# Will this change to a Trainium2 kernel pass its check?

The kernel runs 3 model parts in a row (gemma270, modernb, openelm) on the 8 cores of one Trainium2 chip. It is written with Tile and Bass and kept as a source tree under src/, which a build step joins into one file. The check builds it, runs it in the instruction-level simulator with the race detector on, and compares the outputs with a reference. The source before the change passes.

## The change

~~~diff
--- a/src/common/core.py
+++ b/src/common/core.py
@@ -18,6 +18,8 @@
             self.nc.vector.memset(self.tile("eps")[:, at : at + 1], value)
         at = self.columns[value]
         return self.tile("eps")[:, at : at + 1]
+    def gain_block(self, first, tiles, n):
+        return self.tile("gains")[:, first : first + tiles].unsqueeze(2).to_broadcast([128, tiles, n])
     def gain(self, row):
         return self.tile("gains")[:, row : row + 1]
 
--- a/src/common/norms.py
+++ b/src/common/norms.py
@@ -4,12 +4,16 @@
     for k in range(tiles):
         done = core.nc.tensor.matmul(out, ones[:], src[:, k, :], start=k == 0, stop=k == tiles - 1)
     return done
-def rstd(core, sums, n, eps, tag="rstd", bufs=2, out=None):
+def rstd(core, sums, n, eps, tag="rstd", bufs=2, out=None, plus=None):
     parts, size = sums.shape
     log = core.tmp("rstd_ln", [P, size], F32, bufs)
     if out is None:
         out = core.tmp(tag, [P, size], F32, bufs)
-    core.act(log[0:parts], sums, ACT.Ln, bias=core.eps(n * eps)[0:parts])
+    if plus is None:
+        core.act(log[0:parts], sums, ACT.Ln, bias=core.eps(n * eps)[0:parts])
+    else:
+        core.nc.vector.tensor_tensor(log[0:parts], sums, plus[:], ALU.add)
+        core.act(log[0:parts], log[0:parts], ACT.Ln)
     core.act(out[0:parts], log[0:parts], ACT.Exp, scale=-0.5)
     return out
 def squares(core, src, shape, tag="sq"):
--- a/src/common/stream.py
+++ b/src/common/stream.py
@@ -1,6 +1,6 @@
 from src.common.order import as_written
 RING = 6
-ROW = 256
+ROW = 512
 class Stream:
     def __init__(self, core):
         self.core = core
--- a/src/gemma270/ffn.py
+++ b/src/gemma270/ffn.py
@@ -1,12 +1,14 @@
-from src.common.hw import ACT, ALU, BF16, P
+from src.common.hw import ACT, ALU, BF16, F32, P
 from src.common.matmul import cols, project
-from src.gemma270.config import DIM_TILES, HIDDEN_BANKS, HIDDEN_TILES
-from src.gemma270.project import output_bank
+from src.gemma270.config import DIM_TILES, G_M2, HIDDEN_BANKS, HIDDEN_TILES
+from src.gemma270.project import add_normed, output_bank
 class Ffn:
     def __init__(self, core, i, g):
         self.core, self.i, self.g = core, i, g
         self.acc, self.sums = output_bank(core, g)
         self.last = None
+    def add(self):
+        add_normed(self.core, self.g, self.acc, self.sums, G_M2 + 5 * self.i, self.core.tile(f"g{self.i}.eps2{self.g.tag}"))
     def down(self, f):
         core, s, n = self.core, f"g{self.i}.", self.g.size
         hid, w = core.tile(s + "hid" + self.g.tag), core.stream[f"{s}w_down{f // 4}"]
@@ -15,15 +17,17 @@
             self.last = core.nc.tensor.matmul(self.acc[:, o, :], w[:, f % 4, cols(o)], hid[:, f, :], start=start, stop=stop, skip_group_check=True)
     def run(self, first, last):
         core, s, n, step = self.core, f"g{self.i}.", self.g.size, self.g.hidden_step
-        h, hid = core.tile(s + "h2" + self.g.tag), core.tile(s + "hid" + self.g.tag)
+        h, hid, r = (core.tile(s + t + self.g.tag) for t in ("h2", "hid", "r2"))
         for t in range(first, last, step):
             ps = core.arena.bank(HIDDEN_BANKS[t // step % 2], [step * 2 * n])[:, 0 : step * 2 * n].rearrange("p (f j n) -> p f j n", f=step, j=2)
             for f in range(step):
                 c, at = (t + f) // 4, cols((t + f) % 4)
                 project(core, ps[:, f, 0, :], core.stream[f"{s}w_gate{c}"], at, h, DIM_TILES)
                 project(core, ps[:, f, 1, :], core.stream[f"{s}w_up{c}"], at, h, DIM_TILES)
-            a = core.tmp("act", [P, step, n], BF16, 2)
-            core.act(a[:], ps[:, :, 0, :], ACT.Gelu_apprx_tanh)
+            a = core.tmp("act", [P, step, n], BF16)
+            gate = core.tmp("gate", [P, step, n], F32)
+            core.nc.vector.tensor_tensor(gate[:], ps[:, :, 0, :], r[:].unsqueeze(1).to_broadcast([P, step, n]), ALU.mult)
+            core.act(a[:], gate[:], ACT.Gelu_apprx_tanh)
             core.nc.vector.tensor_tensor(hid[:, t : t + step, :], a[:], ps[:, :, 1, :], ALU.mult)
             for f in range(t - step, t):
                 if f >= 0:
--- a/src/gemma270/plan.py
+++ b/src/gemma270/plan.py
@@ -3,7 +3,7 @@
 from src.common.stream import rows_of
 from src.gemma270.config import A, DIM_TILES, GROUPS, HIDDEN_TILES, LAYERS, TOKENS
 STAGES = ["g0.preA", "g0.preB", "g0.attA", "g0.outA", "g0.ffnA", "g0.attB", "g0.postA", "g1.preA", "g0.outB", "g0.ffnB"]
-STAGES += ["g1.attA", "g1.outA", "g1.preB", "g1.ffnA", "g1.attB", "g1.postA", "g1.outB", "g1.ffnB", "g1.postB"]
+STAGES += ["g1.attA", "g1.preB", "g1.outA", "g1.ffnA", "g1.attB", "g1.postA", "g1.outB", "g1.ffnB", "g1.postB"]
 def buffers():
     n = TOKENS
     b = [
@@ -35,6 +35,8 @@
                 Buf(s + "vals" + t, [g.key_tiles, 256], BF16, s + "pre" + t, s + "attB"),
                 Buf(s + "mix" + t, [2, 4, m], BF16, s + "att" + t, s + "out" + t),
                 Buf(s + "h2" + t, [DIM_TILES, m], BF16, s + "out" + t, s + end),
+                Buf(s + "r2" + t, [m], F32, s + "out" + t, s + end),
+                Buf(s + "eps2" + t, [m], F32, s + "out" + t, f"g{i}.postA" if g is A else "g1.postB" if i else "g1.preB"),
                 Buf(s + "hid" + t, [HIDDEN_TILES, m], BF16, s + "ffn" + t, s + end),
             ]
     return b
--- a/src/gemma270/project.py
+++ b/src/gemma270/project.py
@@ -8,14 +8,16 @@
     bank = core.arena.bank(g.out_bank, [DIM_TILES * n])
     own = g.sum_bank == g.out_bank
     return view(bank, DIM_TILES, n), bank[:, DIM_TILES * n : (DIM_TILES + 1) * n] if own else None
-def add_normed(core, g, ps, sums, first_gain):
+def add_normed(core, g, ps, sums, first_gain, plus=None):
     n, x, v = g.size, core.tile("g.x" + g.tag), core.nc.vector
-    sums = core.arena.bank(g.sum_bank, [n]) if sums is None else sums
-    r = norms.rms(core, sums, ps, DIM_TILES, n, DIM, EPS)
-    z = core.tmp("work_a", [P, DIM_TILES, n], F32)
-    v.tensor_tensor(z[:], ps, r[:].unsqueeze(1).to_broadcast([P, DIM_TILES, n]), ALU.mult)
-    for k in range(DIM_TILES):
-        v.scalar_tensor_tensor(x[:, k, :], z[:, k, :], core.gain(first_gain + k), x[:, k, :], ALU.mult, ALU.add)
+    shape = [P, DIM_TILES, n]
+    sums = core.arena.bank(g.sum_bank, [n])[:, 0:n] if sums is None else sums
+    norms.column_sums(core, sums, norms.squares(core, ps, [DIM_TILES, n]), DIM_TILES)
+    z = core.tmp("work_a", shape, F32)
+    v.tensor_tensor(z[:], ps, core.gain_block(first_gain, DIM_TILES, n), ALU.mult)
+    r = norms.rstd(core, sums, DIM, EPS, plus=plus)
+    v.tensor_tensor(z[:], z[:], r[:].unsqueeze(1).to_broadcast(shape), ALU.mult)
+    v.tensor_tensor(x[:], x[:], z[:], ALU.add)
 def project_out(core, i, g):
     s, n = f"g{i}.", g.size
     m, w = core.tile(s + "mix" + g.tag), core.stream[s + "w_o"]
@@ -23,7 +25,10 @@
     for o in range(DIM_TILES):
         chain(core, ps[:, o, :], [(w[:, 2 * a + e, cols(o)], m[:, e, a, :]) for a in range(4) for e in range(2)])
     add_normed(core, g, ps, sums, G_A2 + 5 * i)
-    x = core.tile("g.x" + g.tag)
-    r = norms.rms(core, core.arena.bank(g.sum_bank, [n]), x[:], DIM_TILES, n, DIM, EPS)
-    norms.scale_columns(core, core.tile(s + "h2" + g.tag), x, lambda t: core.gain(G_M + 5 * i + t), r, DIM_TILES)
+    x, h, r, plus = (core.tile(t + g.tag) for t in ("g.x", s + "h2", s + "r2", s + "eps2"))
+    core.nc.vector.tensor_tensor(h[:], x[:], core.gain_block(G_M + 5 * i, DIM_TILES, n), ALU.mult)
+    sums = core.arena.bank(g.sum_bank, [n])[:, 0:n]
+    norms.column_sums(core, sums, norms.squares(core, x[:], [DIM_TILES, n]), DIM_TILES)
+    norms.rstd(core, sums, DIM, EPS, out=r)
+    core.nc.vector.tensor_scalar(plus[:], sums, DIM * EPS, (DIM * EPS) ** 2, ALU.mult, ALU.add)
 
--- a/src/openelm/attend.py
+++ b/src/openelm/attend.py
@@ -1,7 +1,7 @@
 from src.common import softmax
 from src.common.arena import view
 from src.common.hw import ACT, ALU, BF16, F32, P
-from src.openelm.cache import couple, parts
+from src.openelm.cache import parts
 from src.openelm.config import COUPLES, KEY_PARTS, PAST, ROWS, SEQS, SLOTS
 def rows_of(tile, n, j=None):
     t = tile[:, j, :] if j is not None else tile[:]
@@ -31,13 +31,13 @@
     nc.scalar.copy(pt_new[:], new[0:SEQS, 0:ROWS])
     mix(core, pt, pt_new)
 def mix(core, pt, pt_new):
-    nc, past, v = core.nc, core.stream["o.v_past"], core.tile("o.v")
+    nc, vals, v = core.nc, core.tile("o.vals"), core.tile("o.v")
     ps = view(core.arena.bank(3, [COUPLES * 8]), COUPLES, 8)
     for n in range(COUPLES):
         k = parts(n)
         out = ps[0:k, n, 0 : 4 if n == 4 else 8]
         for j in range(SLOTS):
-            nc.tensor.matmul(out, couple(past, n, j), rows_of(pt, n, j), start=j == 0, stop=False)
+            nc.tensor.matmul(out, vals[:, n, j, 0:k], rows_of(pt, n, j), start=j == 0, stop=False)
         new = v[:, 0:128] if n < 3 else v[:, 128 : 128 + k]
         nc.tensor.matmul(out, new, rows_of(pt_new, n), start=False, stop=True)
     x, y = core.tile("o.mix_x"), core.tile("o.mix_y")
--- a/src/openelm/cache.py
+++ b/src/openelm/cache.py
@@ -1,15 +1,20 @@
 from src.common.arena import view
 from src.common.hw import BF16
 from src.openelm.config import COUPLES, KEY_PARTS, PAST, SLOTS
-def couple(tile, n, j):
-    return tile[:, n, j, 0 : parts(n)]
+PAIRS = [((c, 0), (c, 1)) for c in range(3)] + [((0, 2), (1, 2)), ((2, 2),)]
 def parts(n):
-    return 64 if n == 4 else 128
-def key_columns(core):
+    return 64 * len(PAIRS[n])
+def key_columns(core, n):
     nc, past, keys = core.nc, core.stream["o.k_past"], core.tile("o.keys")
-    for n in range(COUPLES):
-        ps = view(core.arena.bank(7, [1024], BF16), SLOTS, KEY_PARTS)
+    ps = view(core.arena.bank(7, [1024], BF16), SLOTS, KEY_PARTS)
+    for half, (c, k) in enumerate(PAIRS[n]):
         for j in range(SLOTS):
-            nc.tensor.transpose(ps[0 : parts(n), j, :], couple(past, n, j), core.tile("ident")[0:KEY_PARTS, 0:KEY_PARTS])
-        nc.vector.tensor_copy(keys[0 : parts(n), n, 0:PAST], ps[0 : parts(n)].rearrange("p j f -> p (j f)"))
+            out = ps[64 * half : 64 * half + 64, j, :]
+            nc.tensor.transpose(out, past[:, c, k, 64 * j : 64 * j + 64], core.tile("ident")[0:KEY_PARTS, 0:KEY_PARTS])
+    nc.vector.tensor_copy(keys[0 : parts(n), n, 0:PAST], ps[0 : parts(n)].rearrange("p j f -> p (j f)"))
+def value_rows(core):
+    past, vals = core.stream["o.v_past"], core.tile("o.vals")
+    for n, pairs in enumerate(PAIRS):
+        for half, (c, k) in enumerate(pairs):
+            core.nc.gpsimd.tensor_copy(vals[:, n, :, 64 * half : 64 * half + 64], past[:, c, k, :].rearrange("p (j e) -> p j e", j=SLOTS))
 
--- a/src/openelm/plan.py
+++ b/src/openelm/plan.py
@@ -6,6 +6,7 @@
 def buffers():
     return [
         Buf("o.keys", [COUPLES, PAST + 1], BF16, "o.cache", "o.att"),
+        Buf("o.vals", [COUPLES, 8, 128], BF16, "m.ffn", "o.att", parts=120),
         Buf("o.x", [6, SEQS], F32, "o.qkv", "o.out"),
         Buf("o.h", [DIM_TILES, SEQS], BF16, "o.qkv", "o.qkv"),
         Buf("o.qk", [8, SEQS], BF16, "o.qkv", "o.att"),
@@ -27,15 +28,8 @@
         Buf("o.y_rows", [1536], BF16, "end", "end", parts=ALL_SEQS),
     ]
 def cache(core):
-    loads = []
-    for n in ("k_past", "v_past"):
-        own = tokens.own(core, core.ins[f"openelm_{n}"].rearrange("(c r) k (p j) e -> r p c k j e", r=8, j=8))
-        low, high = slice(0, 64), slice(64, 128)
-        rows = slice(0, 120)
-        pieces = [((rows, c, slice(0, 8), half), own[:, c, k]) for c in range(3) for k, half in ((0, low), (1, high))]
-        pieces += [((rows, n, slice(0, 8), half), own[:, c, 2]) for c, n, half in ((0, 3, low), (1, 3, high), (2, 4, low))]
-        loads.append((f"o.{n}", pieces, [5, 8, 128], 120))
-    return loads
+    own = lambda n: tokens.own(core, core.ins[f"openelm_{n}"].rearrange("(c r) k (p j) e -> r p c k (j e)", r=8, j=8))
+    return [(f"o.{n}", own(n), [3, 3, 512], 120) for n in ("k_past", "v_past")]
 def weights(ins):
     w = lambda name: ins[f"openelm_{name}"][:, :]
     heads = w("w_o").rearrange("(k g e) n -> k e g n", k=3, g=4)
--- a/src/schedule.py
+++ b/src/schedule.py
@@ -47,10 +47,11 @@
 def late_loads(core):
     rows = g_config.late_gains(core.ins) + m_config.gain_rows(core.ins) + o_config.gain_rows(core.ins)
     return [(core.tile("gain_rows2"), consts.gain_pieces(18, rows)), m_load.loads(core), consts.table_load(core)]
-def late(core):
+def late_gains(core):
     consts.gain_columns(core, core.tile("gain_rows2"), 18, 88)
     root = 640.0**0.5
     scale_gains(core, [(g_config.G_A2, 30, root, root), (m_config.G_A, 24, 768.0**0.5, 0.0), (o_config.G_M, 12, 1536.0**0.5, 0.0), (o_config.G_KN, 1, 8.0, 0.0)])
+def late_tables(core):
     consts.unpack_tables(core)
     m_load.to_columns(core)
     m_load.mask(core)
@@ -70,23 +71,27 @@
     with behind(core, turned, sent):
         g_load.mask(core)
     with behind(core, *last, sent):
-        late(core)
+        late_gains(core)
     ffn_b = None
     for i in range(2):
+        if i:
+            ffn_b.add()
         with behind(core, *([ffn_b.last] if i else [])):
             g_attend.attend(core, i, A)
+        if i:
+            g_qkv.keys_values(core, i, B)
         g_project.project_out(core, i, A)
         if i:
-            g_project.add_normed(core, B, ffn_b.acc, ffn_b.sums, g_config.G_M2 + 5 * (i - 1))
-            g_qkv.keys_values(core, i, B)
             g_qkv.queries(core, i, B)
         split = 0 if i else 8
         ffn_a = Ffn(core, i, A).run(0, split or 16)
-        with behind(core, *([ffn_a.last] if ffn_a.last else [])):
+        with behind(core, ffn_a.last):
+            if i == 0:
+                late_tables(core)
             g_attend.attend(core, i, B)
         if split:
             ffn_a.run(split, 16)
-        g_project.add_normed(core, A, ffn_a.acc, ffn_a.sums, g_config.G_M2 + 5 * i)
+        ffn_a.add()
         if i == 0:
             g_qkv.tables(core, 1)
             g_qkv.keys_values(core, 1, A)
@@ -95,7 +100,7 @@
             g_output.finish(core, A)
         g_project.project_out(core, i, B)
         ffn_b = Ffn(core, i, B).run(0, 16)
-    g_project.add_normed(core, B, ffn_b.acc, ffn_b.sums, g_config.G_M2 + 5)
+    ffn_b.add()
     g_output.finish(core, B)
     g_output.send(core, A, (4, 5))
     g_output.store(core, A)
@@ -106,15 +111,18 @@
     core.stream = Stream(core)
     begin(core)
     gemma(core)
-    o_cache.key_columns(core)
+    for n in range(5):
+        o_cache.key_columns(core, n)
+    weights = o_plan.weights(core.ins)
+    core.stream.run([*o_plan.cache(core)[1:], *weights[:1]])
     m_qkv.qkv(core)
-    weights = o_plan.weights(core.ins)
     core.stream.hold(core.tile("m.keys"), core.tile("m.vals"))
-    core.stream.run([*o_plan.cache(core)[1:], *weights])
+    core.stream.run(weights[1:])
     m_attend.attend(core)
     g_output.send(core, B, (0, 1))
     m_project.project_out(core)
     m_ffn.ffn(core)
+    o_cache.value_rows(core)
     o_qkv.take(core)
     o_qkv.qkv(core)
     m_output.send(core)
~~~

## Review

The diff doubles ROW from 256 to 512 in src/common/stream.py and splits the stream.run of o_plan.cache(core)[1:] and the OpenELM weights in src/schedule.py into two. What do ROW and RING do to a load, and what do Stream.run and Stream.hold do about order and reuse?

~~~text
$ cat -n src/common/stream.py | sed -n '1,80p'
1	from src.common.order import as_written
2	RING = 6
3	ROW = 256
4	class Stream:
5	    def __init__(self, core):
6	        self.core = core
7	        self.tiles = {}
8	        self.sems = [core.tc.alloc_semaphore(f"load{i}") for i in range(RING)]
9	        self.count = 0
10	        self.held = []
11	    def into(self, tile, pieces):
12	        nc = self.core.nc
13	        pieces = [cut for place, src in pieces for cut in short_rows(tile[place], src)]
14	        sem = self.sems[self.count % RING]
15	        self.count += 1
16	        with self.core.tc.tile_critical(name=f"load{self.count}", done={(sem, 16 * len(pieces)): [tile]}):
17	            if self.held:
18	                nc.sync.keepalive_nop([nc.sync.lower_ap(t[:]) for t in self.held])
19	                self.held = []
20	            for dst, src in pieces:
21	                nc.sync.dma_start(out=dst, in_=src).then_inc(sem, 16)
22	    def load(self, name, source, shape, parts=128):
23	        t = self.core.arena.chunk(name, shape, parts=parts)
24	        self.into(t, source if isinstance(source, list) else [((slice(0, parts),), source)])
25	        self.tiles[name] = t
26	    def run(self, loads):
27	        with as_written(self.core, "SP"):
28	            for x in loads:
29	                self.into(*x) if len(x) == 2 else self.load(*x)
30	    def hold(self, *tiles):
31	        self.held += tiles
32	    def __getitem__(self, name):
33	        return self.tiles[name]
34	def short_rows(dst, src):
35	    n = src.shape[-1]
36	    if n < 2 * ROW:
37	        return [(dst, src)]
38	    at = lambda t, c: t[(*[slice(None)] * (len(t.shape) - 1), slice(c, min(c + ROW, n)))]
39	    return [(at(dst, c), at(src, c)) for c in range(0, n, ROW)]
40	def rows_of(ap, tiles):
41	    return ap.rearrange("(k p) n -> p k n", k=tiles)
~~~

Stream rows: short_rows cuts only when the last dimension reaches 2*ROW (line 36), Stream.load takes memory from core.arena.chunk (line 23), and held tiles are touched by the first load after hold (lines 17-19). Following arena.chunk and arena.bank: where do chunks, Buf tiles and banks lie, and what orders one user after another?

~~~text
$ cat -n src/common/arena.py | sed -n '1,80p'
1	from src.common.hw import BANK_BYTES, BANK_F32, BF16, F32, P, width
2	SBUF_BYTES = 207 * 1024
3	SCRATCH_BYTES = 29 * 1024
4	class Buf:
5	    def __init__(self, name, shape, dtype, first, last, parts=P):
6	        self.name, self.shape, self.dtype, self.first, self.last, self.parts = name, list(shape), dtype, first, last, parts
7	        size = width(dtype)
8	        for n in shape:
9	            size *= n
10	        self.bytes = -(-size // 32) * 32
11	        self.offset = None
12	def lay_out(bufs, stages):
13	    order = {s: i for i, s in enumerate(stages)}
14	    top, done = 0, []
15	    for b in sorted(bufs, key=lambda b: -b.bytes):
16	        lo, hi = order[b.first], order[b.last]
17	        assert lo <= hi, b.name
18	        near = sorted((d for d in done if order[d.first] <= hi and order[d.last] >= lo), key=lambda d: d.offset)
19	        at = 0
20	        for d in near:
21	            if at + b.bytes <= d.offset:
22	                break
23	            at = max(at, d.offset + d.bytes)
24	        b.offset = at
25	        done.append(b)
26	        top = max(top, at + b.bytes)
27	    return top
28	class Arena:
29	    def __init__(self, tc, stack, bufs, stages):
30	        self.bufs = {b.name: b for b in bufs}
31	        assert len(self.bufs) == len(bufs)
32	        self.fixed = lay_out(bufs, stages)
33	        self.ring_bytes = (SBUF_BYTES - SCRATCH_BYTES - self.fixed) // 64 * 64
34	        print("bytes: fixed", self.fixed, "ring", self.ring_bytes)
35	        assert self.ring_bytes > 0
36	        self.sbuf = stack.enter_context(tc.sbuf_pool(name="arena", bufs=1))
37	        self.psum = stack.enter_context(tc.psum_pool(name="banks", bufs=1))
38	        self.at = 0
39	        self.count = 0
40	        self.tiles = {}
41	    def tile(self, name):
42	        if name not in self.tiles:
43	            b = self.bufs[name]
44	            self.tiles[name] = self.sbuf.tile([b.parts, *b.shape], b.dtype, name=f"a_{b.name}", tag=f"a_{b.name}", offset=b.offset)
45	        return self.tiles[name]
46	    def chunk(self, name, shape, dtype=BF16, parts=P):
47	        size = width(dtype)
48	        for n in shape:
49	            size *= n
50	        size = -(-size // 64) * 64
51	        if self.at + size > self.ring_bytes:
52	            self.at = 0
53	        at, self.at = self.at, self.at + size
54	        return self.sbuf.tile([parts, *shape], dtype, name=f"w_{name}", tag=f"w_{name}", offset=self.fixed + at)
55	    def bank(self, first, shape, dtype=F32, parts=P):
56	        size = width(dtype)
57	        for n in shape:
58	            size *= n
59	        banks = -(-size // BANK_BYTES)
60	        assert first + banks <= 8
61	        self.count += 1
62	        whole = self.psum.tile([P, banks * BANK_F32 * 4 // width(dtype)], dtype, name=f"b{first}_{self.count}", tag=f"b{first}_{self.count}", offset=first * BANK_BYTES)
63	        return whole
64	def view(tile, *dims, parts=P, start=0):
65	    n = 1
66	    for d in dims:
67	        n *= d
68	    flat = tile[0:parts, start : start + n]
69	    if len(dims) == 1:
70	        return flat
71	    names = "abcd"[: len(dims)]
72	    return flat.rearrange(f"p ({' '.join(names)}) -> p {' '.join(names)}", **dict(zip(names, dims)))
~~~

Arena.lay_out lets two Bufs share bytes when their stage ranges do not meet (lines 18-24), and tiles are made at first use (lines 41-45), so where stage order departs from code order, tiles whose uses interleave may be given the same bytes. The diff swaps g1.preB and g1.outA in STAGES, yet keeps queries of B after project_out of A. Which Bufs in src/gemma270/plan.py end in g1.preB, and which begin in g1.outA?

~~~text
$ cat -n src/gemma270/plan.py | sed -n '1,60p'
1	from src.common.arena import Buf
2	from src.common.hw import BF16, F32, I32
3	from src.common.stream import rows_of
4	from src.gemma270.config import A, DIM_TILES, GROUPS, HIDDEN_TILES, LAYERS, TOKENS
5	STAGES = ["g0.preA", "g0.preB", "g0.attA", "g0.outA", "g0.ffnA", "g0.attB", "g0.postA", "g1.preA", "g0.outB", "g0.ffnB"]
6	STAGES += ["g1.attA", "g1.outA", "g1.preB", "g1.ffnA", "g1.attB", "g1.postA", "g1.outB", "g1.ffnB", "g1.postB"]
7	def buffers():
8	    n = TOKENS
9	    b = [
10	        Buf("g.x_rows", [2, 640], BF16, "load", "load", parts=80),
11	        Buf("g.turn_rows", [2, 2, 128], BF16, "load", "load", parts=80),
12	        Buf("g.cos", [n], F32, "load", "g1.preA"),
13	        Buf("g.sin", [n], F32, "load", "g1.preA"),
14	        Buf("g.key_pos", [256], I32, "g0.preB", "g0.preB"),
15	        Buf("g.mask", [256], BF16, "g0.preB", "g1.attB"),
16	        Buf("g.y", [DIM_TILES, n], BF16, "g1.postA", "m.out"),
17	    ]
18	    for g in GROUPS:
19	        b.append(Buf("g.x" + g.tag, [DIM_TILES, g.size], F32, "load", "g1.post" + g.tag))
20	        b.append(Buf("g.y_rows" + g.tag, [2, 640], BF16, "g1.postA", "m.out", parts=g.size // 2))
21	    for i in range(LAYERS):
22	        for kind in ("qc", "qs", "kc", "ks"):
23	            b.append(Buf(f"g{i}.{kind}", [2, n], F32, f"g{i}.preA" if i == 0 else "g0.ffnA", f"g{i}.preB"))
24	        for g in GROUPS:
25	            s, t, m = f"g{i}.", g.tag, g.size
26	            end = "attB" if g is A else "ffnB"
27	            b += [
28	                Buf(s + "h" + t, [DIM_TILES, m], BF16, s + "pre" + t, s + "pre" + t),
29	                Buf(s + "k" + t, [2, m], BF16, s + "pre" + t, s + "att" + t),
30	                Buf(s + "v" + t, [256], BF16, s + "pre" + t, s + "att" + t, parts=m),
31	                Buf(s + "q" + t, [2, g.blocks, 4, 32], BF16, s + "pre" + t, s + "att" + t),
32	                Buf(s + "qsq" + t, [2, g.blocks, 4, 32], BF16, s + "pre" + t, s + "att" + t),
33	                Buf(s + "rq" + t, [g.blocks], F32, s + "att" + t, s + "att" + t),
34	                Buf(s + "keys" + t, [8, 2, m], BF16, s + "pre" + t, s + "attB"),
35	                Buf(s + "vals" + t, [g.key_tiles, 256], BF16, s + "pre" + t, s + "attB"),
36	                Buf(s + "mix" + t, [2, 4, m], BF16, s + "att" + t, s + "out" + t),
37	                Buf(s + "h2" + t, [DIM_TILES, m], BF16, s + "out" + t, s + end),
38	                Buf(s + "hid" + t, [HIDDEN_TILES, m], BF16, s + "ffn" + t, s + end),
39	            ]
40	    return b
41	def weights(ins, i):
42	    w = lambda name: ins[f"gemma270_{name}"][i]
43	    s = f"g{i}."
44	    loads = [
45	        (s + "w_k", rows_of(w("w_k"), 5), [5, 256]),
46	        (s + "w_v", rows_of(w("w_v"), 5), [5, 256]),
47	        (s + "w_q", rows_of(w("w_q"), 5), [5, 1024]),
48	        (s + "w_o", rows_of(w("w_o"), 8), [8, 640]),
49	    ]
50	    for c in range(4):
51	        cols = slice(512 * c, 512 * c + 512)
52	        loads.append((f"{s}w_gate{c}", rows_of(w("w_gate")[:, cols], 5), [5, 512]))
53	        loads.append((f"{s}w_up{c}", rows_of(w("w_up")[:, cols], 5), [5, 512]))
54	        loads.append((f"{s}w_down{c}", rows_of(w("w_down")[cols, :], 4), [4, 640]))
55	    return loads
~~~

g1.hB lives in g1.preB alone (line 28); g1.qc, g1.qs, g1.kc, g1.ks end in g1.preB (lines 22-23); g1.h2A begins in g1.outA (line 37), as do the diff's r2A and eps2A. Continuing from the diff's hunks in src/schedule.py: what is the stage list, the code order of each call, and the order lock that behind imposes?

~~~text
$ cat -n src/schedule.py | sed -n '1,80p'
1	from src.common import consts, core as core_module
2	from src.common.arena import Arena, Buf
3	from src.common.hw import BF16, F32
4	from src.common.order import as_written, behind
5	from src.common.stream import Stream
6	from src.gemma270 import attend as g_attend, config as g_config, load as g_load, output as g_output, plan as g_plan, project as g_project, qkv as g_qkv
7	from src.gemma270.config import A, B
8	from src.gemma270.ffn import Ffn
9	from src.modernb import attend as m_attend, config as m_config, ffn as m_ffn, load as m_load, output as m_output, plan as m_plan, project as m_project, qkv as m_qkv
10	from src.openelm import attend as o_attend, cache as o_cache, config as o_config, ffn as o_ffn, output as o_output, plan as o_plan, project as o_project, qkv as o_qkv
11	STAGES = ["load"] + g_plan.STAGES[:2] + ["late"] + g_plan.STAGES[2:]
12	STAGES += ["o.cache", "m.qkv", "m.att", "m.out", "m.ffn", "o.qkv", "o.att", "o.out", "o.ffn", "end"]
13	def buffers():
14	    shared = [
15	        Buf("tables", [132], F32, "load", "late"),
16	        Buf("gain_rows", [128], BF16, "load", "load", parts=18),
17	        Buf("gain_rows2", [128], BF16, "load", "late", parts=70),
18	        Buf("gains", [88], F32, "load", "end"),
19	        Buf("ident", [128], BF16, "load", "end"),
20	        Buf("ones", [128], BF16, "load", "end"),
21	        Buf("head_ones", [128], BF16, "load", "end"),
22	        Buf("turn", [128], BF16, "late", "end"),
23	        Buf("owner", [4], BF16, "late", "end"),
24	        Buf("where", [2], F32, "load", "late"),
25	        Buf("eps", [8], F32, "load", "end"),
26	    ]
27	    return shared + g_plan.buffers() + m_plan.buffers() + o_plan.buffers()
28	def scale_gains(core, parts):
29	    g = core.tile("gains")
30	    for first, count, scale, shift in parts:
31	        consts.affine(core, g[:, first : first + count], g[:, first : first + count], scale, shift)
32	def begin(core):
33	    core.act.want("Exp")
34	    consts.make(core)
35	    x, turn = g_load.loads(core)
36	    gains = core.tile("gain_rows")
37	    for place, src in consts.gain_pieces(0, g_config.early_gains(core.ins)):
38	        core.nc.scalar.dma_start(out=gains[place], in_=src)
39	    consts.where(core)
40	    weights = g_plan.weights(core.ins, 0)
41	    core.stream.run([x, weights[0], turn, *weights[1:4], *late_loads(core)])
42	    g_load.x_to_columns(core)
43	    consts.gain_columns(core, gains, 0, 18)
44	    root = 640.0**0.5
45	    scale_gains(core, [(g_config.G_A, 10, root, root), (g_config.G_KN, 4, 16.0, 0.0)])
46	    g_load.turns_to_columns(core)
47	def late_loads(core):
48	    rows = g_config.late_gains(core.ins) + m_config.gain_rows(core.ins) + o_config.gain_rows(core.ins)
49	    return [(core.tile("gain_rows2"), consts.gain_pieces(18, rows)), m_load.loads(core), consts.table_load(core)]
50	def late(core):
51	    consts.gain_columns(core, core.tile("gain_rows2"), 18, 88)
52	    root = 640.0**0.5
53	    scale_gains(core, [(g_config.G_A2, 30, root, root), (m_config.G_A, 24, 768.0**0.5, 0.0), (o_config.G_M, 12, 1536.0**0.5, 0.0), (o_config.G_KN, 1, 8.0, 0.0)])
54	    consts.unpack_tables(core)
55	    m_load.to_columns(core)
56	    m_load.mask(core)
57	def gemma(core):
58	    keys, _ = o_plan.cache(core)
59	    first, rest = g_plan.weights(core.ins, 0)[4:6], g_plan.weights(core.ins, 0)[6:]
60	    g_qkv.tables(core, 0, "k", on_act=True)
61	    g_qkv.keys_values(core, 0, A)
62	    core.stream.run(first)
63	    core.stream.hold(core.tile("g0.keysA"), core.tile("g0.valsA"))
64	    core.stream.run([*rest, *g_plan.weights(core.ins, 1), keys, *m_plan.weights(core.ins)])
65	    sent, matmul = g_qkv.keys_values(core, 0, B)
66	    g_qkv.tables(core, 0, "q", on_act=True)
67	    with behind(core, matmul), as_written(core, "PE"):
68	        _, turned = g_qkv.queries(core, 0, A)
69	        last = g_qkv.queries(core, 0, B)
70	    with behind(core, turned, sent):
71	        g_load.mask(core)
72	    with behind(core, *last, sent):
73	        late(core)
74	    ffn_b = None
75	    for i in range(2):
76	        with behind(core, *([ffn_b.last] if i else [])):
77	            g_attend.attend(core, i, A)
78	        g_project.project_out(core, i, A)
79	        if i:
80	            g_project.add_normed(core, B, ffn_b.acc, ffn_b.sums, g_config.G_M2 + 5 * (i - 1))
~~~

late runs unpack_tables, m_load.to_columns and m_load.mask before attention (lines 50-56, 72-73); the diff's late_tables runs them after ffn_a.run, yet tables and where end in stage late (lines 15, 24). The import of m_plan (line 9) leads on: which Bufs in src/modernb/plan.py end in late, and with what sizes?

~~~text
$ cat -n src/modernb/plan.py | sed -n '1,60p'
1	from src.common.arena import Buf
2	from src.common.hw import BF16, F32, I32
3	from src.common.stream import rows_of
4	from src.modernb.config import DIM_TILES, HIDDEN_TILES, TOKENS
5	def buffers():
6	    n = TOKENS
7	    return [
8	        Buf("m.turn_rows", [2, 4, 32], BF16, "late", "late", parts=n),
9	        Buf("m.turn_raw", [2, 32], BF16, "load", "late", parts=n),
10	        Buf("m.cos", [n], F32, "late", "m.qkv"),
11	        Buf("m.sin", [n], F32, "late", "m.qkv"),
12	        Buf("m.key_pos", [512], I32, "late", "late"),
13	        Buf("m.gap", [512], F32, "late", "late"),
14	        Buf("m.mask", [512], BF16, "late", "m.att"),
15	        Buf("m.x", [DIM_TILES, n], F32, "m.qkv", "m.ffn"),
16	        Buf("m.xb", [DIM_TILES, n], BF16, "m.qkv", "m.ffn"),
17	        Buf("m.h", [DIM_TILES, n], BF16, "m.qkv", "m.qkv"),
18	        Buf("m.k", [DIM_TILES, n], BF16, "m.qkv", "m.att"),
19	        Buf("m.v", [768], BF16, "m.qkv", "m.att", parts=n),
20	        Buf("m.q", [DIM_TILES, 2, n], BF16, "m.qkv", "m.att"),
21	        Buf("m.keys", [8, DIM_TILES, n], BF16, "m.qkv", "m.att"),
22	        Buf("m.vals", [4, 768], BF16, "m.qkv", "m.att"),
23	        Buf("m.mix", [DIM_TILES, n], BF16, "m.att", "m.out"),
24	        Buf("m.h2", [DIM_TILES, n], BF16, "m.out", "m.ffn"),
25	        Buf("m.hid", [HIDDEN_TILES, n], BF16, "m.ffn", "m.ffn"),
26	        Buf("m.y", [DIM_TILES, n], BF16, "m.ffn", "end"),
27	        Buf("m.y_rows", [768], BF16, "m.ffn", "end", parts=n),
28	    ]
29	def weights(ins):
30	    w = lambda name: ins[f"modernb_{name}"][:, :]
31	    return [
32	        ("m.w_k", rows_of(w("w_k"), 6), [6, 768]),
33	        ("m.w_v", rows_of(w("w_v"), 6), [6, 768]),
34	        ("m.w_q", rows_of(w("w_q"), 6), [6, 768]),
35	        ("m.w_o", rows_of(w("w_o"), 6), [6, 768]),
36	        ("m.w_gate", rows_of(w("w_gate"), 6), [6, 1152]),
37	        ("m.w_up", rows_of(w("w_up"), 6), [6, 1152]),
38	        ("m.w_down", rows_of(w("w_down"), 9), [9, 768]),
39	    ]
~~~

m.turn_rows, m.turn_raw, m.key_pos and m.gap end in late (lines 8-13), so in the changed order some tiles of g0.attA to g0.ffnA are made before them or before their last use. Whether bytes meet depends on sizes in these Buf lists: what are TOKENS, DIM_TILES, HIDDEN_TILES and each group's size, blocks and key_tiles?

~~~text
$ grep -rnE '^(TOKENS|DIM_TILES|HIDDEN_TILES|GROUPS|ALL_SEQS|SEQS|COUPLES|PAST|SLOTS|ROWS|KEY_PARTS|LAYERS|HIDDEN_BANKS|A|B)\b.* = |^[A-Z_]+, .* = |self\.[a-z_, .]*(blocks|key_tiles|hidden_step|sum_bank|size).* = |Group\(|def (blocks|key_tiles|hidden_step)' src
src/modernb/config.py:1:TOKENS = 64
src/modernb/config.py:3:DIM_TILES = 6
src/modernb/config.py:5:HIDDEN_TILES = 9
src/modernb/config.py:9:G_A, G_M = 48, 54
src/common/transpose.py:2:def blocks(core, out, srcs, rows):
src/common/hw.py:3:ACT, ALU, AX = mybir.ActivationFunctionType, mybir.AluOpType, mybir.AxisListType
src/gemma270/config.py:1:LAYERS = 2
src/gemma270/config.py:2:DIM_TILES = 5
src/gemma270/config.py:6:HIDDEN_TILES = 16
src/gemma270/config.py:8:TOKENS = 160
src/gemma270/config.py:11:        self.tag, self.first, self.size = tag, first, size
src/gemma270/config.py:13:        self.blocks = size // 32
src/gemma270/config.py:15:        self.key_tiles = size // 16
src/gemma270/config.py:16:        self.hidden_step = hidden_step
src/gemma270/config.py:18:        self.out_bank, self.sum_bank = banks["out"], banks["sums"]
src/gemma270/config.py:19:A = Group("A", 0, 64, 4, scores=(4, 5), turn=(0, 7), mix=6, out=3, sums=3)
src/gemma270/config.py:20:B = Group("B", 64, 96, 2, scores=(4, 5, 6, 7), turn=(0, 1), mix=2, out=2, sums=1)
src/gemma270/config.py:21:GROUPS = (A, B)
src/gemma270/config.py:22:HIDDEN_BANKS = (0, 1)
src/gemma270/config.py:23:KEY_BANK, VALUE_BANK, QUERY_BANKS = 4, 5, (6, 7)
src/gemma270/config.py:24:G_A, G_QN, G_KN, G_A2, G_M, G_M2 = 0, 10, 14, 18, 28, 38
src/openelm/config.py:1:SEQS = 3
src/openelm/config.py:3:DIM_TILES = 12
src/openelm/config.py:7:PAST = 960
src/openelm/config.py:8:SLOTS = 8
src/openelm/config.py:9:KEY_PARTS = 120
src/openelm/config.py:10:COUPLES = 5
src/openelm/config.py:11:ROWS = 36
src/openelm/config.py:13:ALL_SEQS = 24
src/openelm/config.py:14:G_A, G_M, G_QN, G_KN, COS, SIN = 60, 72, 84, 85, 86, 87
~~~

Sizes: group A is 64 wide, B 96, HIDDEN_TILES 16, gemma TOKENS 160. lay_out over the printed Bufs gives m.key_pos offset 10240 (after keysB 3072, valsB 3072, keysA 2048, valsA 2048), the same as g0.hidA. Following self.sbuf.tile with an offset (arena.py line 44): where does the library release or overlap-check such a tile?

~~~text
$ grep -rnE 'overlap|released|def release|def tile\(|deadlock' lib/concourse
(library or docs, not printed)
~~~

That list showed deadlock reports in lib/concourse/tile_scheduler.py lines 95-191 and a pool tile method in tile_rust.pyi line 111, but no body deciding it. Following sbuf.tile's offset argument into docs/: what happens when a tile is made on bytes of a tile that still has later reads or writes?

~~~text
$ grep -rnE 'offset=|explicit offset|slot.*(wait|free|release)|release.*(tile|slot)|last (use|access|read)|deadlock' docs
(library or docs, not printed)
~~~

The docs search pointed to docs/trainium-docs/programming-models/02-tile.md lines 48-69: tiles placed by offset are allowed to overlap, and the first write of one waits for the last use of those written before it on its bytes. What exactly does that page say of a tile that is read or written again after another tile took its bytes?

~~~text
$ cat -n docs/trainium-docs/programming-models/02-tile.md | sed -n '46,68p'
(library or docs, not printed)
~~~

By line 48, the first write of a tile placed by offset waits for the last use of the tiles written before it on its bytes. lay_out, continued by size, gives tables (544 bytes, load to late) and g0.h2A (640 bytes, outA to attB) the same offset 27200. From late_tables and both Buf names: which lines of src name the tables, where, h2 and turn_raw tiles and behind?

~~~text
$ grep -rnE '"(tables|where|m\.turn_raw|m\.turn_rows|m\.gap)"|"h2"|def (behind|as_written|unpack_tables|table_load|where)|unpack_tables\(|[ ]behind\(' src
src/modernb/plan.py:8:        Buf("m.turn_rows", [2, 4, 32], BF16, "late", "late", parts=n),
src/modernb/plan.py:9:        Buf("m.turn_raw", [2, 32], BF16, "load", "late", parts=n),
src/modernb/plan.py:13:        Buf("m.gap", [512], F32, "late", "late"),
src/modernb/load.py:7:    return core.tile("m.turn_raw"), [((slice(0, TOKENS), j), own(name)) for j, name in enumerate(("cos", "sin"))]
src/modernb/load.py:9:    turn, nc = core.tile("m.turn_rows"), core.nc
src/modernb/load.py:10:    nc.gpsimd.tensor_copy(turn[:], core.tile("m.turn_raw")[:].unsqueeze(2).to_broadcast([TOKENS, 2, 4, 32]))
src/modernb/load.py:18:    pos, gap, out = core.tile("m.key_pos"), core.tile("m.gap"), core.tile("m.mask")
src/modernb/load.py:20:    nc.vector.tensor_scalar(gap[:], pos[:], core.tile("where")[:, 1:2], None, ALU.subtract)
src/schedule.py:15:        Buf("tables", [132], F32, "load", "late"),
src/schedule.py:24:        Buf("where", [2], F32, "load", "late"),
src/schedule.py:54:    consts.unpack_tables(core)
src/schedule.py:67:    with behind(core, matmul), as_written(core, "PE"):
src/schedule.py:70:    with behind(core, turned, sent):
src/schedule.py:72:    with behind(core, *last, sent):
src/schedule.py:76:        with behind(core, *([ffn_b.last] if i else [])):
src/schedule.py:85:        with behind(core, *([ffn_a.last] if ffn_a.last else [])):
src/common/order.py:9:def as_written(core, *engines):
src/common/order.py:13:def behind(core, *earlier):
src/common/consts.py:37:def where(core):
src/common/consts.py:39:    core.nc.gpsimd.dma_start(out=core.tile("where")[:], in_=tokens.own(core, table[:, :, :], core.pool_pid))
src/common/consts.py:40:def table_load(core):
src/common/consts.py:41:    table = core.nc.inline_tensor(np.concatenate([rotation(), owners()], axis=1), name="tables")
src/common/consts.py:42:    return core.tile("tables"), [((slice(0, P),), table[:, :])]
src/common/consts.py:43:def unpack_tables(core):
src/common/consts.py:44:    raw = core.tile("tables")
src/gemma270/project.py:28:    norms.scale_columns(core, core.tile(s + "h2" + g.tag), x, lambda t: core.gain(G_M + 5 * i + t), r, DIM_TILES)
src/gemma270/plan.py:37:                Buf(s + "h2" + t, [DIM_TILES, m], BF16, s + "out" + t, s + end),
src/gemma270/ffn.py:18:        h, hid = core.tile(s + "h2" + self.g.tag), core.tile(s + "hid" + self.g.tag)
src/gemma270/load.py:32:    nc.vector.tensor_scalar(out[:], pos[:], core.tile("where")[:, 0:1], NEG, ALU.is_gt, ALU.mult)
~~~

tables is loaded by consts.py lines 40-42 and taken by unpack_tables at line 44; h2 is named at project.py 28 and ffn.py 18. The grep put behind at src/common/order.py line 13. Does behind make each of its instructions wait on the given matmul, or does it only lower a priority?

~~~text
$ cat -n src/common/order.py | sed -n '1,45p'
1	from contextlib import ExitStack, contextmanager
2	from concourse import mybir
3	def ins_of(x):
4	    return getattr(x, "ins", x)
5	def after(core, later, *earlier):
6	    info = mybir.DependencyInfo(mybir.DependencyClass.NoSync, mybir.DependencyReason.DATA)
7	    for e in earlier:
8	        core.tc.add_manual_dep(ins_of(later), ins_of(e).name, info, reason="order set by hand")
9	def as_written(core, *engines):
10	    names = {"PE": mybir.EngineType.PE, "DVE": mybir.EngineType.DVE, "ACT": mybir.EngineType.Activation, "Pool": mybir.EngineType.Pool, "SP": mybir.EngineType.SP}
11	    return core.tc.manual_schedule(engines={names[e] for e in engines})
12	@contextmanager
13	def behind(core, *earlier):
14	    with ExitStack() as stack:
15	        for e in earlier:
16	            stack.enter_context(core.tc.issue_after(ins_of(e)))
17	        yield
~~~

The same grep put unpack_tables at src/common/consts.py line 43, with raw as core.tile of tables at line 44; the offset of g0.h2A falls on those bytes. Which engines read raw there, and into which tiles does it go?

~~~text
$ cat -n src/common/consts.py | sed -n '30,60p'
30	    nc.gpsimd.affine_select(ident[:], ident[:], [[-1, P]], ALU.is_equal, 0.0, base=0, channel_multiplier=1)
31	    nc.vector.memset(core.tile("ones")[:], 1.0)
32	    heads = core.tile("head_ones")
33	    nc.vector.memset(heads[:], 0.0)
34	    for half in range(2):
35	        cut = slice(64 * half, 64 * half + 64)
36	        nc.vector.memset(heads[cut, cut], 1.0)
37	def where(core):
38	    table = core.nc.inline_tensor(row_positions(), name="row_positions")
39	    core.nc.gpsimd.dma_start(out=core.tile("where")[:], in_=tokens.own(core, table[:, :, :], core.pool_pid))
40	def table_load(core):
41	    table = core.nc.inline_tensor(np.concatenate([rotation(), owners()], axis=1), name="tables")
42	    return core.tile("tables"), [((slice(0, P),), table[:, :])]
43	def unpack_tables(core):
44	    raw = core.tile("tables")
45	    core.nc.vector.tensor_copy(core.tile("turn")[:], raw[:, 0:P])
46	    core.nc.vector.tensor_copy(core.tile("owner")[:], raw[:, P : P + 4])
47	def gain_pieces(first, rows):
48	    pieces = []
49	    for ap, row, count, copies in rows:
50	        span = P // copies
51	        for c in range(copies):
52	            pieces.append(((slice(row - first, row - first + count), slice(c * span, (c + 1) * span)), ap))
53	    return pieces
54	def gain_columns(core, rows, first, last):
55	    n = last - first
56	    ps = core.arena.bank(7, [n], BF16)
57	    core.nc.tensor.transpose(ps[:, 0:n], rows[0:n], core.tile("ident")[0:n, 0:n])
58	    core.nc.vector.tensor_copy(core.tile("gains")[:, first:last], ps[:, 0:n])
59	def affine(core, out, src, scale, shift):
60	    core.nc.vector.tensor_scalar(out, src, scale, shift, ALU.mult, ALU.add)
~~~

behind enters issue_after for the given matmul (order.py 13-17); consts.py 43-46 shows two vector copies reading tables into turn and owner. With h2A at the same offset, a circle of waits is likely; issue_after's body was not read. Does the run of the changed kernel stop on it?

## Verdict

1. The diff moves unpack_tables from before g0 attention A into late_tables, behind ffn_a.last. Stage late stays: tables ends in late, g0.h2A begins in g0.outA.
2. lay_out (arena.py 12-26) sorts by size. For tables (544 bytes, load to late), live Bufs fill 0-27200: keysB, valsB, keysA, valsA to 10240; m.key_pos, m.gap to 14336; xB to 16256; qB, qsqB to 19328; xA to 20608; ks to 21888; g.key_pos to 22912; qA, qsqA to 24960; hB to 25920; cos, sin to 27200. Offset 27200.
3. g0.h2A (640 bytes) finds hidA, mixB, xB, qB, qsqB, xA, g1.qc to g1.ks up to 25728, then cos and sin to 27200. Gaps of 512 and 192 are too small. Offset 27200.
4. Before, late finished with tables ahead of project_out. Now h2A's first write waits for the last use of tables (02-tile.md 48), the copies of consts.py 45-46; these stand in the block behind ffn_a.last (order.py 13-16), whose hidden values need h2A. If behind holds the copies back, which the lines read do not show, the waits close a circle; a refusal by the scheduler is likely.
5. m.key_pos meets hidA at 10240, and g1.h2A meets g1.qc at 20608: likely waits alone, not closed by read lines. PSUM banks, ROW, semaphore counts, o.vals and the OpenELM load order also stay open, weighed lower.

Forecast: deadlock.

## The check

~~~text
tile_stack_gemma270_modernb_openelm.py: 41 modules, 1382 lines
E   concourse.bass_interp.DeadlockException: Deadlock detected!
E   Tile a_g1.qc_1326 (needed by I-1328, InstTensorScalarPtr from src/common/rope.py:7) is waiting for a slot of tag 'a_g1.qc' (without tag= or offset=, a tile's tag is its name) of pool 'arena' (bufs=1); live tiles on the bytes of that tag's free slots: a_m.turn_rows_956.
E   Tile a_g1.keysA_1335 (needed by I-1337, InstRemoteDMABroadcastHostgenTriggerAnt from src/common/exchange.py:5) is waiting for a slot of tag 'a_g1.keysA' (without tag= or offset=, a tile's tag is its name) of pool 'arena' (bufs=1); live tiles on the bytes of that tag's free slots: a_g0.keysA_239.
E   Tile a_g1.valsA_1336 (needed by I-1337, InstRemoteDMABroadcastHostgenTriggerAnt from src/common/exchange.py:5) is waiting for a slot of tag 'a_g1.valsA' (without tag= or offset=, a tile's tag is its name) of pool 'arena' (bufs=1); live tiles on the bytes of that tag's free slots: a_g0.valsA_240.
E   Tile w_o.v_past_3050 (needed by I-4564, InstRemoteWaitInc from src/common/stream.py:16) is waiting for a slot of tag 'w_o.v_past' (without tag= or offset=, a tile's tag is its name) of pool 'arena' (bufs=1); live tiles on the bytes of that tag's free slots: w_g1.w_down0_403, w_g1.w_up0_398.
E   Tile w_g1.w_gate3_438 (needed by I-4509, InstRemoteWaitInc from src/common/stream.py:16) is waiting for a slot of tag 'w_g1.w_gate3' (without tag= or offset=, a tile's tag is its name) of pool 'arena' (bufs=1); live tiles on the bytes of that tag's free slots: w_g0.w_o_155.
E   Tile a_g0.h2A_821 (needed by I-824, InstTensorTensor from src/gemma270/project.py:29) is waiting for a slot of tag 'a_g0.h2A' (without tag= or offset=, a tile's tag is its name) of pool 'arena' (bufs=1); live tiles on the bytes of that tag's free slots: a_where_123.
E   If tiles on the same bytes must be live at the same time, give one of them other bytes, for example with offset= or a larger ring window.
Core 0 deadlocked waiting for tile slot a_g1.qc_1326 (space=SB, bytes=163840, tag=Some("a_g1.qc_arena_95")) in I-1328
Core 0 deadlocked waiting for tile slot a_g1.qc_1326 (space=SB, bytes=163840, tag=Some("a_g1.qc_arena_95")) in I-1330
Core 0 deadlocked waiting for tile slot a_g1.keysA_1335 (space=SB, bytes=262144, tag=Some("a_g1.keysA_arena_95")) in I-1337
Core 0 deadlocked waiting for tile slot a_g1.valsA_1336 (space=SB, bytes=262144, tag=Some("a_g1.valsA_arena_95")) in I-1337
Core 0 deadlocked waiting for tile slot w_o.v_past_3050 (space=SB, bytes=1179648, tag=Some("w_o.v_past_arena_95")) in I-4564
Core 0 deadlocked waiting for tile slot w_g1.w_gate3_438 (space=SB, bytes=655360, tag=Some("w_g1.w_gate3_arena_95")) in I-4509
Core 0 deadlocked waiting for tile slot a_g0.h2A_821 (space=SB, bytes=81920, tag=Some("a_g0.h2A_arena_95")) in I-824
(cores stuck: [0]; every core's waits and its program are in check.log)
1 failed
~~~

## Finding the cause

The build stopped: a_g0.h2A, written at src/gemma270/project.py:29, waits for a_where, and a_g1.qc waits for a_m.turn_rows; the run did not name tables, which the forecast had named. What does check.log list around a_where and m.turn_rows?

~~~text
$ grep -rnE 'bytes: fixed|a_where|m\.turn_rows|m\.key_pos|m\.gap|modernb/load|issue_after|consts.py:4[56]' check.log
699:Core 0, ins I-959, InstMatmult from src/modernb/load.py:13 deadlocked waiting for instruction I-932, InstMatmult from src/gemma270/ffn.py:17 to start in instruction I-959
700:Core 0, ins I-959, InstMatmult from src/modernb/load.py:13 deadlocked waiting for instruction I-951, InstMatmult from src/gemma270/ffn.py:17 to start in instruction I-959
701:Core 0, ins I-960, InstMatmult from src/modernb/load.py:13 deadlocked waiting for instruction I-959, InstMatmult from src/modernb/load.py:13 to start in instruction I-960
702:Core 0, ins I-960, InstMatmult from src/modernb/load.py:13 deadlocked waiting for instruction I-951, InstMatmult from src/gemma270/ffn.py:17 to start in instruction I-960
703:Core 0, ins I-962, InstTensorCopy from src/modernb/load.py:15 deadlocked waiting for instruction I-960, InstMatmult from src/modernb/load.py:13 to complete in instruction I-962
704:Core 0, ins I-962, InstTensorCopy from src/modernb/load.py:15 deadlocked waiting for instruction I-959, InstMatmult from src/modernb/load.py:13 to complete in instruction I-962
705:Core 0, ins I-964, InstTensorCopy from src/modernb/load.py:15 deadlocked waiting for instruction I-960, InstMatmult from src/modernb/load.py:13 to complete in instruction I-964
706:Core 0, ins I-964, InstTensorCopy from src/modernb/load.py:15 deadlocked waiting for instruction I-962, InstTensorCopy from src/modernb/load.py:15 to start in instruction I-964
707:Core 0, ins I-968, InstIota from src/modernb/load.py:19 deadlocked waiting for instruction I-885, InstTensorTensor from src/gemma270/ffn.py:31 to start in instruction I-968
708:Core 0, ins I-969, InstTensorScalarPtr from src/modernb/load.py:20 deadlocked waiting for instruction I-968, InstIota from src/modernb/load.py:19 to complete in instruction I-969
709:Core 0, ins I-970, InstTensorScalarPtr from src/modernb/load.py:21 deadlocked waiting for instruction I-969, InstTensorScalarPtr from src/modernb/load.py:20 to complete in instruction I-970
710:Core 0, ins I-971, InstTensorScalarPtr from src/modernb/load.py:22 deadlocked waiting for instruction I-970, InstTensorScalarPtr from src/modernb/load.py:21 to complete in instruction I-971
871:Core 0, ins I-1051, InstTensorCopy from src/gemma270/attend.py:51 deadlocked waiting for instruction I-969, InstTensorScalarPtr from src/modernb/load.py:20 to start in instruction I-1051
1026:Core 0, ins I-1110, InstTensorCopy from src/gemma270/attend.py:51 deadlocked waiting for instruction I-969, InstTensorScalarPtr from src/modernb/load.py:20 to start in instruction I-1110
1147:Core 0, ins I-1149, InstTensorCopy from src/gemma270/attend.py:51 deadlocked waiting for instruction I-969, InstTensorScalarPtr from src/modernb/load.py:20 to start in instruction I-1149
2055:Core 0, ins I-1344, InstMatmult from src/common/norms.py:5 deadlocked waiting for instruction I-959, InstMatmult from src/modernb/load.py:13 to start in instruction I-1344
[cut]
~~~

The stop names a_where, whose reader src/modernb/load.py line 20 was printed in the earlier list, and a_m.turn_rows, whose maker is line 9 of that file. In what order do to_columns and mask read and write where, m.turn_rows, m.key_pos and m.gap, and on which engines and banks?

~~~text
$ cat -n src/modernb/load.py | sed -n '1,40p'
1	from src.common import tokens
2	from src.common.arena import view
3	from src.common.hw import ALU, BF16, NEG
4	from src.modernb.config import TOKENS, WINDOW
5	def loads(core):
6	    own = lambda name: tokens.own(core, core.ins[f"modernb_{name}"].rearrange("(i r) f -> r i f", r=8))
7	    return core.tile("m.turn_raw"), [((slice(0, TOKENS), j), own(name)) for j, name in enumerate(("cos", "sin"))]
8	def to_columns(core):
9	    turn, nc = core.tile("m.turn_rows"), core.nc
10	    nc.gpsimd.tensor_copy(turn[:], core.tile("m.turn_raw")[:].unsqueeze(2).to_broadcast([TOKENS, 2, 4, 32]))
11	    ps = view(core.arena.bank(3, [2 * TOKENS], BF16), 2, TOKENS)
12	    for j, name in enumerate(("m.cos", "m.sin")):
13	        nc.tensor.transpose(ps[:, j, :], turn[:, j].rearrange("p c f -> p (c f)"), core.tile("ident")[0:TOKENS, 0:TOKENS])
14	    for j, name in enumerate(("m.cos", "m.sin")):
15	        nc.vector.tensor_copy(core.tile(name)[:], ps[:, j, :])
16	def mask(core):
17	    nc = core.nc
18	    pos, gap, out = core.tile("m.key_pos"), core.tile("m.gap"), core.tile("m.mask")
19	    nc.gpsimd.iota(pos[:], [[128, 4], [1, 8], [8, 16]], base=0, channel_multiplier=0)
20	    nc.vector.tensor_scalar(gap[:], pos[:], core.tile("where")[:, 1:2], None, ALU.subtract)
21	    nc.vector.scalar_tensor_tensor(gap[:], gap[:], -1.0, gap[:], ALU.mult, ALU.max)
22	    nc.vector.tensor_scalar(out[:], gap[:], float(WINDOW), NEG, ALU.is_gt, ALU.mult)
~~~

behind enters core.tc.issue_after (src/common/order.py 16), and the stop shows m.turn_rows already live although h2A, on which the ffn matmul rests, is not yet placed. Where does docs/ speak of issue_after, and what does its text promise about which instructions it holds back?

~~~text
$ grep -rnE issue_after docs
(library or docs, not printed)
~~~

Check.log shows I-968 (load.py:19) waiting for I-885 (ffn.py:31) and I-969 (load.py:20), the reader of where, waiting for I-968; by 02-tile.md 556, issue_after gives an edge to the named instruction from the block's instructions on that instruction's engine, except that a collective's ready signals get none and a critical section on several engines may get none. Which lines over src use the stage name late, and hence move if that stage moves?

~~~text
$ grep -rnE '"late"|late_gains|late_tables|"(turn|owner|m\.cos|m\.sin|m\.mask)"' src
src/modernb/plan.py:8:        Buf("m.turn_rows", [2, 4, 32], BF16, "late", "late", parts=n),
src/modernb/plan.py:9:        Buf("m.turn_raw", [2, 32], BF16, "load", "late", parts=n),
src/modernb/plan.py:10:        Buf("m.cos", [n], F32, "late", "m.qkv"),
src/modernb/plan.py:11:        Buf("m.sin", [n], F32, "late", "m.qkv"),
src/modernb/plan.py:12:        Buf("m.key_pos", [512], I32, "late", "late"),
src/modernb/plan.py:13:        Buf("m.gap", [512], F32, "late", "late"),
src/modernb/plan.py:14:        Buf("m.mask", [512], BF16, "late", "m.att"),
src/modernb/attend.py:11:    core.nc.tensor.matmul(ps[:, 0:512], core.tile("ident")[:], core.tile("m.mask")[:], start=False, stop=True)
src/modernb/load.py:12:    for j, name in enumerate(("m.cos", "m.sin")):
src/modernb/load.py:14:    for j, name in enumerate(("m.cos", "m.sin")):
src/modernb/load.py:18:    pos, gap, out = core.tile("m.key_pos"), core.tile("m.gap"), core.tile("m.mask")
src/modernb/qkv.py:23:    nc.tensor.matmul(ps2.rearrange("p k n -> p (k n)"), core.tile("turn")[:], x[:].rearrange("p k n -> p (k n)"), start=True, stop=True)
src/modernb/qkv.py:26:    nc.vector.tensor_tensor(a[:], x[:], spread("m.cos"), ALU.mult)
src/modernb/qkv.py:27:    nc.vector.tensor_tensor(b[:], ps2, spread("m.sin"), ALU.mult)
src/schedule.py:11:STAGES = ["load"] + g_plan.STAGES[:2] + ["late"] + g_plan.STAGES[2:]
src/schedule.py:15:        Buf("tables", [132], F32, "load", "late"),
src/schedule.py:17:        Buf("gain_rows2", [128], BF16, "load", "late", parts=70),
src/schedule.py:22:        Buf("turn", [128], BF16, "late", "end"),
src/schedule.py:23:        Buf("owner", [4], BF16, "late", "end"),
src/schedule.py:24:        Buf("where", [2], F32, "load", "late"),
src/schedule.py:48:    rows = g_config.late_gains(core.ins) + m_config.gain_rows(core.ins) + o_config.gain_rows(core.ins)
src/schedule.py:50:def late_gains(core):
src/schedule.py:54:def late_tables(core):
src/schedule.py:74:        late_gains(core)
src/schedule.py:90:                late_tables(core)
src/common/consts.py:45:    core.nc.vector.tensor_copy(core.tile("turn")[:], raw[:, 0:P])
src/common/consts.py:46:    core.nc.vector.tensor_copy(core.tile("owner")[:], raw[:, P : P + 4])
src/gemma270/config.py:17:        self.score_banks, self.turn_banks, self.mix_bank = banks["scores"], banks["turn"], banks["mix"]
src/gemma270/config.py:29:def late_gains(ins):
src/openelm/attend.py:24:    nc.vector.tensor_scalar(own[0:ROWS], core.tile("owner")[0:ROWS, 0:SEQS], p[:, PAST : PAST + 1], None, ALU.mult)
src/openelm/qkv.py:45:    nc.tensor.matmul(turned[:, 0:24], core.tile("turn")[:], x[:], start=True, stop=True)
~~~

The stop also holds up acttable.py line 15 (I-1521 behind I-968), and the diff leaves queries of B after project_out of A. Does src/common/acttable.py force activations into the written order?

~~~text
$ cat -n src/common/acttable.py | sed -n '1,50p'
1	from src.common.order import after
2	SETS = {"Exp": "natural_log_exp_and_others", "Ln": "natural_log_exp_and_others", "Gelu_apprx_tanh": "gelu_apprx_tanh_and_others", "Silu": "silu_and_others"}
3	class ActTable:
4	    def __init__(self, core):
5	        self.core, self.set, self.load, self.used = core, None, None, []
6	    def want(self, name):
7	        if SETS[name] != self.set:
8	            self.set = SETS[name]
9	            self.load = self.core.nc.scalar.preload_act_table_set(self.set)
10	            if self.used:
11	                after(self.core, self.load, *self.used)
12	            self.used = []
13	    def __call__(self, out, in_, func, **kw):
14	        self.want(func.name)
15	        done = self.core.nc.scalar.activation(out, in_, func, **kw)
16	        after(self.core, done, self.load)
17	        self.used.append(done)
18	        return done
~~~

The diff places g1.preB before g1.outA while queries of B follow project_out of A in src/schedule.py. Which g1 tiles does src/gemma270/qkv.py read in queries and in keys_values, and on which banks and engines?

~~~text
$ cat -n src/gemma270/qkv.py | sed -n '1,75p'
1	from src.common import exchange, norms, rope
2	from src.common.arena import view
3	from src.common.hw import ACT
4	from src.common.matmul import chain, cols, project
5	from src.common.order import as_written
6	from src.gemma270.config import DIM, DIM_TILES, EPS, G_A, G_KN, G_QN, HEAD, KEY_BANK, QUERY_BANKS, VALUE_BANK
7	def tables(core, i, kinds="kq", on_act=False):
8	    s = f"g{i}."
9	    cos, sin = core.tile("g.cos"), core.tile("g.sin")
10	    for kind in kinds:
11	        first = G_KN if kind == "k" else G_QN
12	        lo, hi = core.gain(first + 2 * i), core.gain(first + 2 * i + 1)
13	        rope.pair_tables(core, core.tile(f"{s}{kind}c"), core.tile(f"{s}{kind}s"), cos[:], sin[:], lo, hi, on_act)
14	def keys_values(core, i, g):
15	    s, n, w = f"g{i}.", g.size, core.stream
16	    x, h, k, v = (core.tile(t + g.tag) for t in ("g.x", s + "h", s + "k", s + "v"))
17	    all_keys, all_vals = core.tile(s + "keys" + g.tag), core.tile(s + "vals" + g.tag)
18	    with exchange.opened(core, [all_keys, all_vals], 2, stream=g.tag) as cc, as_written(core, "PE"):
19	        r = norms.rms(core, core.arena.bank(g.sum_bank, [n]), x[:], DIM_TILES, n, DIM, EPS)
20	        norms.scale_columns(core, h, x, lambda t: core.gain(G_A + 5 * i + t), r, DIM_TILES)
21	        ps = view(core.arena.bank(KEY_BANK, [2 * n]), 2, n)
22	        for e in range(2):
23	            project(core, ps[:, e, :], w[s + "w_k"], cols(e), h, DIM_TILES)
24	        ps_v = core.arena.bank(VALUE_BANK, [256])
25	        chain(core, ps_v[0:n, 0:256], [(h[:, d, :], w[s + "w_v"][:, d, :]) for d in range(DIM_TILES)])
26	        sums = core.arena.bank(g.sum_bank, [n])[:, 0:n]
27	        norm_sums = norms.column_sums(core, sums, norms.squares(core, ps, [2, n]), 2)
28	        r = norms.rstd(core, sums, HEAD, EPS)
29	        c, sn = (core.tile(f"{s}k{t}")[:, :, g.cols] for t in "cs")
30	        rope.turn_key(core, k, ps, c, sn, r, n)
31	        exchange.gather(core, cc, 0, [(all_keys[:].rearrange("p r e n -> p r (e n)"), k[:].rearrange("p e n -> p (e n)"), "R p f -> S p R f", None)], all_keys)
32	        core.nc.scalar.copy(v[:], ps_v[0:n, 0:256])
33	        exchange.gather(core, cc, 1, [(all_vals[:], v[:], "R (j i) e -> S (R i) j e", dict(i=16))], all_vals)
34	        return cc.last_trigger, norm_sums
35	def queries(core, i, g):
36	    s, n = f"g{i}.", g.size
37	    h, q, sq = (core.tile(s + t + g.tag) for t in ("h", "q", "qsq"))
38	    heads = 512 // (2 * n)
39	    c, sn = (core.tile(f"{s}q{x}")[:, :, g.cols] for x in "cs")
40	    for j, first in enumerate(range(0, 4, heads)):
41	        ps = core.arena.bank(QUERY_BANKS[j], [heads * 2 * n])[:, 0 : heads * 2 * n].rearrange("p (h e n) -> p h e n", h=heads, e=2)
42	        for a in range(heads):
43	            for e in range(2):
44	                done = project(core, ps[:, a, e, :], core.stream[s + "w_q"], cols(2 * (first + a) + e), h, DIM_TILES)
45	        part = slice(first, first + heads)
46	        rows = lambda t, e: t[:, e, :, part, :].rearrange("p b h q -> p h b q")
47	        for e in range(2):
48	            core.nc.scalar.activation(rows(sq, e), ps[:, :, e, :].rearrange("p h (b q) -> p h b q", q=32), ACT.Square)
49	        turned = rope.turn_queries(core, lambda e: rows(q, e), ps, c, sn, heads, n)
50	    return done, turned
51	def row_scales(core, i, g):
52	    s = f"g{i}."
53	    sq = core.tile(s + "qsq" + g.tag)
54	    sums = core.arena.bank(g.sum_bank, [g.blocks])
55	    for b in range(g.blocks):
56	        flat = lambda e: sq[:, e, b].rearrange("p h q -> p (h q)")
57	        chain(core, sums[:, b : b + 1], [(flat(e), core.tile("ones")[:, 0:1]) for e in range(2)])
58	    norms.rstd(core, sums[:, 0 : g.blocks], HEAD, EPS, out=core.tile(s + "rq" + g.tag))
~~~

qkv.py lines 35-50 show that queries reads h and the q tables and writes q and qsq, with no read of h2; acttable.py lines 8-12 put a new table load behind the activations since the load before, and line 16 puts each activation behind its load. The grep put every late Buf in schedule.py or modernb/plan.py. Does the build finish once stage late stands where late_tables runs?

The message names a_g0.h2A (project.py:29), waiting for bytes on which a_where is live. where is last read by I-969 (modernb/load.py:20), which waits for the iota I-968 (load.py:19) into m.key_pos; check.log has I-968 waiting for I-885, the first hid write (gemma270/ffn.py:31). hid needs h2A, so the circle is h2A, hidA, m.key_pos, m.gap, where, h2A. schedule.py:11 still puts stage late before g0.attA, so lay_out lets where share bytes with h2A and lets m.key_pos share bytes with hidA. The change set this off by calling late_tables (schedule.py:90) after ffn_a.run. m.turn_rows, live on the bytes of g1.qc, shows the same stale stage. The circle through tables forecast earlier was not it: ffn_a.last is a PE matmul, and the copies are on the vector engine.

~~~diff
--- a/src/schedule.py
+++ b/src/schedule.py
@@ -8,7 +8,7 @@
 from src.gemma270.ffn import Ffn
 from src.modernb import attend as m_attend, config as m_config, ffn as m_ffn, load as m_load, output as m_output, plan as m_plan, project as m_project, qkv as m_qkv
 from src.openelm import attend as o_attend, cache as o_cache, config as o_config, ffn as o_ffn, output as o_output, plan as o_plan, project as o_project, qkv as o_qkv
-STAGES = ["load"] + g_plan.STAGES[:2] + ["late"] + g_plan.STAGES[2:]
+STAGES = ["load"] + g_plan.STAGES[:5] + ["late"] + g_plan.STAGES[5:]
 STAGES += ["o.cache", "m.qkv", "m.att", "m.out", "m.ffn", "o.qkv", "o.att", "o.out", "o.ffn", "end"]
 def buffers():
     shared = [
~~~

With late between g0.ffnA and g0.attB, where and m.key_pos no longer share bytes with h2A or hidA, so the build likely finishes and the outputs likely match. The ring likely shrinks by a few kilobytes at most. The bank 3 transposes of load.py:13 likely wait for ffn_a.last.

~~~text
tile_stack_gemma270_modernb_openelm.py: 41 modules, 1382 lines
E   ValueError: Unable to balance aps with more than 3 dims for APs w_o.k_past_453 and openelm_k_past with shapes [120, 9, 1, 512] and [120, 3, 3, 512]; aps [[4608, 120], [512, 9], [1, 1], [1, 512]] and [[512, 120], [1474560, 3], [61440, 3], [1, 512]]
E     Generated at src/common/stream.py:21
E   ant_traceback:   File "test_sim_stack_gemma270_modernb_openelm.py", line 1161, in test_tile_stack_gemma270_modernb_openelm
E       _rtest()
E     File "test_sim_stack_gemma270_modernb_openelm.py", line 867, in test_tile_stack_gemma270_modernb_openelm
E       _ret = tile_stack_gemma270_modernb_openelm_kernel(tc, ins, outs)
E     File "src/main.py:12, in tile_stack_gemma270_modernb_openelm_kernel
E       schedule__run(tc, stack, ins, outs)
E     File "src/schedule.py:113, in schedule__run
E       schedule__gemma(core)
E     File "src/schedule.py:65, in schedule__gemma
E       core.stream.run([*rest, *gemma270_plan__weights(core.ins, 1), keys, *modernb_plan__weights(core.ins)])
E     File "src/common/stream.py:29, in run
E       self.into(*x) if len(x) == 2 else self.load(*x)
E     File "src/common/stream.py:24, in load
E       self.into(t, source if isinstance(source, list) else [((slice(0, parts),), source)])
E     File "src/common/stream.py:21, in into
E       nc.sync.dma_start(out=dst, in_=src).then_inc(sem, 16)
E   I-456:  SP DMACopy wait:S[PE_88]>=752 wait:S[load1]>=112 out=[sym_ap(w_o.k_past_453), R64[SP_bcreg0_lo:SP_bcreg0_hi]] in=[sym_ap(openelm_k_past), R64[SP_bcreg0_lo:SP_bcreg0_hi]] queue=qSPDynamicHW mode=Copy oob_is_err=True cce_op=AluOpType.bypass single_packet=False ant_dge_precooked=False  update:S[load1]+=16 layer=timed_kernel
1 failed
~~~

The deadlock did not return, and the stop is now the load of o.k_past at stream.py:21: its source has four dimensions, 120, 3, 3 and 512, and the message refuses more than 3. Which lines of src define and use tokens.own, the past tiles and cache, so that a load per c can replace it?

~~~text
$ grep -rnE 'def own|tokens\.own|own\(|k_past|v_past|o_plan\.cache|def cache' src
src/modernb/load.py:6:    own = lambda name: tokens.own(core, core.ins[f"modernb_{name}"].rearrange("(i r) f -> r i f", r=8))
src/modernb/load.py:7:    return core.tile("m.turn_raw"), [((slice(0, TOKENS), j), own(name)) for j, name in enumerate(("cos", "sin"))]
src/schedule.py:59:    keys, _ = o_plan.cache(core)
src/schedule.py:117:    core.stream.run([*o_plan.cache(core)[1:], *weights[:1]])
src/common/tokens.py:2:def own(core, ap, pid=None):
src/common/consts.py:13:def owners():
src/common/consts.py:39:    core.nc.gpsimd.dma_start(out=core.tile("where")[:], in_=tokens.own(core, table[:, :, :], core.pool_pid))
src/gemma270/ffn.py:12:    def down(self, f):
src/gemma270/ffn.py:34:                    self.down(f)
src/gemma270/ffn.py:37:                self.down(f)
src/gemma270/load.py:6:    own = lambda name: tokens.own(core, core.ins[f"gemma270_{name}"].rearrange("(i r s) f -> r i s f", r=8, s=2))
src/gemma270/load.py:8:    x = core.tile("g.x_rows"), [((rows,), own("x"))]
src/gemma270/load.py:9:    turn = core.tile("g.turn_rows"), [((rows, j), own(name)) for j, name in enumerate(("cos", "sin"))]
src/openelm/plan.py:30:def cache(core):
src/openelm/plan.py:31:    own = lambda n: tokens.own(core, core.ins[f"openelm_{n}"].rearrange("(c r) k (p j) e -> r p c k (j e)", r=8, j=8))
src/openelm/plan.py:32:    return [(f"o.{n}", own(n), [3, 3, 512], 120) for n in ("k_past", "v_past")]
src/openelm/cache.py:8:    nc, past, keys = core.nc, core.stream["o.k_past"], core.tile("o.keys")
src/openelm/cache.py:16:    past, vals = core.stream["o.v_past"], core.tile("o.vals")
~~~

The same stop leads to tokens.own, used at src/openelm/plan.py line 31, which picks the share of each core out of the rearranged source. Does src/common/tokens.py return a view that can be indexed once more by c, and does it emit anything at each use?

~~~text
$ cat -n src/common/tokens.py | sed -n '1,40p'
1	import concourse.bass as bass
2	def own(core, ap, pid=None):
3	    pid = core.pid if pid is None else pid
4	    names = "abcdef"[: len(ap.shape) - 1]
5	    dims = " ".join(names)
6	    first = names[0]
7	    cut = ap[(bass.ds(pid, 1), *[slice(None)] * len(names))]
8	    return cut.rearrange(f"z {dims} -> (z {first}) {dims[2:]}" if len(names) > 1 else f"z {first} -> (z {first})")
~~~

tokens.py lines 2-8 only slice by core and rearrange, so the result is a view that takes one more index; openelm/plan.py lines 31-32 hand it over as one four-dimensional piece, and cache.py lines 13 and 19 read the tile by c and k. Does the kernel pass with one piece per c?

The message refuses the DMA of stream.py:21 for w_o.k_past: the source is 120, 3, 3 and 512 with strides 512, 1474560, 61440 and 1, which is four dimensions, more than the 3 that the message names. The tile side merges c and k into 9 rows of 512, but the strides of the source, 1474560 for c and 61440 for k, do not merge, as 3 times 61440 is not 1474560. The change set this off in openelm/plan.py:31-32, where cache hands own(n) over whole; the old pieces were cut at each c and k. The new rows of 512 stay whole, since ROW is 512 and stream.py cuts only from 1024. One piece for each c leaves 120, 3 and 512. The deadlock came first and hid this refusal.

~~~diff
--- a/src/openelm/plan.py
+++ b/src/openelm/plan.py
@@ -29,7 +29,7 @@
     ]
 def cache(core):
     own = lambda n: tokens.own(core, core.ins[f"openelm_{n}"].rearrange("(c r) k (p j) e -> r p c k (j e)", r=8, j=8))
-    return [(f"o.{n}", own(n), [3, 3, 512], 120) for n in ("k_past", "v_past")]
+    return [(f"o.{n}", [((slice(0, 120), c), own(n)[:, c]) for c in range(3)], [3, 3, 512], 120) for n in ("k_past", "v_past")]
 def weights(ins):
     w = lambda name: ins[f"openelm_{name}"][:, :]
     heads = w("w_o").rearrange("(k g e) n -> k e g n", k=3, g=4)
~~~

Each piece of k_past and v_past then has three dimensions, 120, 3 and 512, on both sides, so the DMA is likely accepted and Stream.into counts 48 for each load. The run on 8 cores likely starts and the outputs likely match; what the simulator has not yet reached stays open.

~~~text
tile_stack_gemma270_modernb_openelm.py: 41 modules, 1382 lines
Relative error of output 0 in the simulator: 5.274e-03
Relative error of output 1 in the simulator: 6.055e-03
Relative error of output 2 in the simulator: 6.312e-03
1 passed
~~~

The fix was run again with one part left out at a time (lines of the changed kernel):
- src/openelm/plan.py:32: needed; without it: E   ValueError: Unable to balance aps with more than 3 dims for APs w_o.k_past_453 and openelm_k_past with shapes [120, 9, 1, 512] and [120, 3, 3, 512]; aps [[4608, 120], [512, 9], [1, 1], [1, 512]] a
- src/schedule.py:11: needed; without it: E   concourse.bass_interp.DeadlockException: Deadlock detected!

## Why

The change calls late_tables after ffn_a.run, but src/schedule.py:11 kept stage late before g0.attA. The build stopped with g0.h2A waiting for bytes on which where was live; a reader of where (modernb/load.py:20) waited for the m.key_pos iota, and that iota, in check.log, for the first hid write, which needs h2A. Moving line 11 ended that deadlock, and leaving it out brought one back; no run isolates one byte pair.

The forecast that the build would then finish missed openelm/plan.py:32: its four-dimensional DMA source was refused until cut per c.

In the original, stage late and the calls of unpack_tables, to_columns and mask both preceded g0 attention A, and in the passing version both preceded g0 attention B; in the deadlocked one only the calls had moved.

Read before the verdict: src/common/stream.py:1-80, src/common/arena.py:1-80, src/gemma270/plan.py:1-60, src/schedule.py:1-80, src/modernb/plan.py:1-60, docs/trainium-docs/programming-models/02-tile.md:46-68, src/common/order.py:1-45, src/common/consts.py:30-60.
